# Will this change to a Trainium2 kernel pass its check?

The kernel runs 4 model parts in a row (deberta, fastc, griffin, zamba) on the 8 cores of one Trainium2 chip. It is written with Tile and Bass and kept as a source tree under src/, which a build step joins into one file. The check builds it, runs it in the instruction-level simulator with the race detector on, and compares the outputs with a reference. The source before the change passes.

## The change

~~~diff
--- a/src/common/fold.py
+++ b/src/common/fold.py
@@ -5,23 +5,26 @@
     diag = k.sb(name, [128, n, 128], BF)
     diagonals(k, diag[:], 128, col)
 def jobs(k, out, raw, diag, n_k):
-    def one(kt):
+    def one(kt, act_only=False):
         w, n = raw(), out.shape[2]
         ps = k.ps(BANKS[kt % 2], [128, 512], F32)
         for i, part in enumerate((kt, n_k + kt)):
             k.nc.tensor.matmul(ps[:, :n], lhsT=k[diag][:, part, :], rhs=w[:, part, :], start=i == 0, stop=i == 1)
-        if kt % 2:
+        if kt % 2 or act_only:
             k.nc.scalar.copy(out=out[:, kt, :], in_=ps[:, :n])
         else:
             k.nc.vector.tensor_copy(out=out[:, kt, :], in_=ps[:, :n])
-    return [lambda kt=kt: one(kt) for kt in range(n_k)]
+    return [lambda act_only=False, kt=kt: one(kt, act_only) for kt in range(n_k)]
 def narrow_job(k, out, raw, diag, n_k):
-    def all_tiles():
+    def all_tiles(act_only=False):
         w, n = raw(), out.shape[2]
         ps = k.ps(BANKS[0], [128, n_k, n], F32)
         for kt in range(n_k):
             for i, part in enumerate((kt, n_k + kt)):
                 k.nc.tensor.matmul(ps[:, kt, :], lhsT=k[diag][:, part, :], rhs=w[:, part, :], start=i == 0, stop=i == 1)
-        k.nc.vector.tensor_copy(out=out, in_=ps[:])
+        if act_only:
+            k.nc.scalar.copy(out=out, in_=ps[:])
+        else:
+            k.nc.vector.tensor_copy(out=out, in_=ps[:])
     return all_tiles
 
--- a/src/common/kit.py
+++ b/src/common/kit.py
@@ -24,9 +24,9 @@
         self.nc.scalar.activation(out=self.sb("spare", [128, 1], F32)[:], in_=self["neghalf"][:], func=func)
     def later(self, *jobs):
         self.jobs += jobs
-    def idle(self, count):
+    def idle(self, count, act_only=False):
         for _ in range(min(count, len(self.jobs))):
-            self.jobs.pop(0)()
+            self.jobs.pop(0)(act_only)
     def open(self, *roots, **dsts):
         if self.window:
             self.window.close()
--- a/src/common/norms.py
+++ b/src/common/norms.py
@@ -10,7 +10,8 @@
     nc.vector.tensor_scalar(out=r[:n], in0=var, scalar1=scale, scalar2=eps, op0=ALU.mult, op1=ALU.add)
     nc.gpsimd.tensor_tensor(out=r[:n], in0=r[:n], in1=k["neghalf"][:n], op=ALU.pow)
     return r[:n]
-def layer_stats(k, x, eps, parts=(), add=None, dummies=WARM):
+def layer_stats(k, x, eps, parts=(), add=None, dummies=WARM, jobs=0):
+    k.idle(jobs, True)
     warm.keep(k, WARM_BANK, dummies)
     n, width = x.shape
     st, mv = k.sb("ln_stats", [128, width // CHUNK, 6], F32), k.sb("ln_mv", [128, 2], F32)
--- a/src/fastc/tail.py
+++ b/src/fastc/tail.py
@@ -3,7 +3,7 @@
 from src.fastc.config import D, EPS, OWN
 def run(k):
     x4 = k["f_x4"]
-    mean, rstd = norms.layer_stats(k, x4[:], EPS)
+    mean, rstd = norms.layer_stats(k, x4[:], EPS, dummies=2, jobs=5)
     n, y1 = k.sb("f_n5", [OWN, D], F32), k.sb("y1", [OWN, D])
     norms.affine(k, y1[:], n[:], x4[:], mean, rstd, k["f_gout"][:], k["f_bout"][:])
 
--- a/src/griffin/inproj.py
+++ b/src/griffin/inproj.py
@@ -9,15 +9,15 @@
     channels.expect(k, root, h=k.sb("g_h", [128, KB // 2, 2 * 768])[:], rs=k.sb("g_rs", [1, 768], F32)[:], **more)
 def gather(k):
     nc, y1 = k.nc, k["y1"]
-    (y1T, parts), sq, ss = norms.pair_tile(k, "g_y1T", KB, OWN), k.sb("f_n5", [OWN, BLOCK], F32), k.sb("ln_mv", [128, 2], F32)
+    y1T, sq, ss = k.sb("g_y1T", [128, KB // 2, OWN, 2]), k.sb("f_n5", [OWN, BLOCK], F32), k.sb("ln_mv", [128, 2], F32)
     def evac(lo, ps):
-        for f in range(KB):
-            nc.vector.tensor_copy(out=parts[f], in_=ps[:, f, :])
-    norms.turn(k, Banks(k, [4]), y1[:], KB, evac)
-    k.window.post("h", y1T, repeat="R p k f -> S p k (R f)")
+        nc.vector.tensor_copy(out=y1T[:].rearrange("p k t j -> p k j t"), in_=ps[:].rearrange("p (k j) t -> p k j t", j=2))
+    norms.turn(k, Banks(k, [6]), y1[:], KB, evac)
+    k.window.post("h", y1T[:].rearrange("p k t j -> p k (t j)"), repeat="R p k f -> S p k (R f)")
     nc.scalar.activation(out=sq[:], in_=y1[:], func=AF.Square, accum_out=ss[:OWN, 0:1])
+    k.idle(3, True)
     rstd = norms.rstd_of(k, ss[:OWN, 0:1], OWN, EPS, 1.0 / BLOCK)
-    ps, row = k.ps(5, [128, OWN], F32), k.sb("g_row", [1, OWN], F32)
+    ps, row = k.ps(7, [128, OWN], F32), k.sb("g_row", [1, OWN], F32)
     nc.tensor.matmul(ps[:1], lhsT=rstd, rhs=k["ident32"][:OWN, :OWN], start=True, stop=True)
     nc.vector.tensor_copy(out=row[:], in_=ps[:1])
     k.window.post("rs", row[:], repeat="R p t -> S p (R t)")
--- a/src/schedule.py
+++ b/src/schedule.py
@@ -69,28 +69,28 @@
     f_output.run(k)
     f_conv.run(k)
     g_inputs.fold_weights(k)
+    z_inputs.fold_weights(k)
     f_ffn.second(k, lambda: k.idle(4))
     k.t["y1_part"] = export.rows(k, 1, 96, 512)
     g_inproj.expect(k, k["y1_part"], **z_inproj.destinations(k))
     f_tail.run(k)
 def griffin(k):
-    z_inputs.fold_weights(k)
     g_inproj.gather(k)
     g_inproj.prepare(k)
-    k.idle(8)
+    k.idle(9)
     g_inproj.spread(k)
     g_inproj.residual(k)
     parts = [g_inproj.project(k, half) for half in range(2)]
     k.window.deliver(k["y1"][:])
     k.table(AF.Exp)
-    k.idle(4)
+    k.idle(7)
     sums = [g_recurrent.gates(k, half, banks) for half, banks in enumerate(((0, 1, 2), (3, 6, 7)))]
     for half in range(2):
         g_recurrent.scan(k, half, sums[half], *parts[half])
-    k.idle(2)
+    warm.keep(k, 4, 16)
     for half in range(2):
         g_output.project(k, half)
-        k.idle(2)
+        warm.keep(k, 4, 6)
     export.store(k, 1, k["y1_part"])
     k.t["g_hiddens"] = hiddens = [g_mlp.Hidden(k, half, banks) for banks in [Banks(k, [0, 1, 2, 3])] for half in range(2)]
     hiddens[0].begin()
~~~

## Review

The change moves fold jobs and gather banks 4 and 5 to 6 and 7, and fills g_y1T with one rearranged copy. This read asks in what order src/schedule.py runs the phases around the moved jobs.

~~~text
$ cat -n src/schedule.py | sed -n '1,80p'
1	from contextlib import ExitStack
2	from src.common import consts, export, mlp, warm
3	from src.common.arena import Arena, Banks
4	from src.common.counts import CountSets
5	from src.common.kit import AF, Kit
6	from src.common.stream import Stream
7	from src.deberta import attention as d_attention
8	from src.deberta import inputs as d_inputs
9	from src.deberta import mlp as d_mlp
10	from src.deberta import output as d_output
11	from src.deberta import plan as d_plan
12	from src.deberta import qkv as d_qkv
13	from src.deberta.config import STAGES as D_STAGES
14	from src.fastc import attention as f_attention
15	from src.fastc import conv as f_conv
16	from src.fastc import ffn as f_ffn
17	from src.fastc import inputs as f_inputs
18	from src.fastc import output as f_output
19	from src.fastc import plan as f_plan
20	from src.fastc import qkv as f_qkv
21	from src.fastc import tail as f_tail
22	from src.fastc.config import STAGES as F_STAGES
23	from src.griffin import inproj as g_inproj
24	from src.griffin import inputs as g_inputs
25	from src.griffin import mlp as g_mlp
26	from src.griffin import output as g_output
27	from src.griffin import plan as g_plan
28	from src.griffin import recurrent as g_recurrent
29	from src.griffin.config import STAGES as G_STAGES
30	from src.zamba import inproj as z_inproj
31	from src.zamba import inputs as z_inputs
32	from src.zamba import output as z_output
33	from src.zamba import plan as z_plan
34	from src.zamba import ssd as z_ssd
35	from src.zamba.config import STAGES as Z_STAGES
36	STAGES = D_STAGES + F_STAGES + G_STAGES + Z_STAGES
37	def load_inputs(k):
38	    d_inputs.load(k)
39	    f_inputs.load(k)
40	def load_later_inputs(k):
41	    g_inputs.load(k)
42	    z_inputs.load(k)
43	def build_griffin(k):
44	    k["g_cols_"].build(k, 4)
45	    g_inputs.build(k)
46	def build_zamba(k):
47	    k["z_cols_"].build(k, 6)
48	    z_inputs.build(k)
49	def deberta(k):
50	    d_inputs.turn_x(k)
51	    d_qkv.first(k)
52	    d_attention.run(k, lambda: load_later_inputs(k))
53	    f_inputs.patterns(k)
54	    f_inputs.spread_tables(k)
55	    d_output.run(k)
56	    rest = d_mlp.run(k, lambda: z_inputs.load_steps(k), lambda: f_inputs.turn(k))
57	    z_inputs.patterns(k)
58	    return rest
59	def fastc(k, rest):
60	    y0 = export.rows(k, 0, 96, 768)
61	    f_qkv.expect(k, y0)
62	    def behind_norm():
63	        rest()
64	        f_inputs.build(k)
65	    f_ffn.first(k, lambda: build_griffin(k), behind_norm)
66	    f_qkv.run(k, lambda: build_zamba(k))
67	    f_attention.run(k)
68	    export.store(k, 0, y0)
69	    f_output.run(k)
70	    f_conv.run(k)
71	    g_inputs.fold_weights(k)
72	    f_ffn.second(k, lambda: k.idle(4))
73	    k.t["y1_part"] = export.rows(k, 1, 96, 512)
74	    g_inproj.expect(k, k["y1_part"], **z_inproj.destinations(k))
75	    f_tail.run(k)
76	def griffin(k):
77	    z_inputs.fold_weights(k)
78	    g_inproj.gather(k)
79	    g_inproj.prepare(k)
80	    k.idle(8)
~~~

The lines show z_inputs.fold_weights ran after f_tail.run and g_inproj.gather followed it; the change puts it before f_ffn.second. This search asks for every place in src that queues, drains or defines jobs, since the changed idle passes an argument to each job.

~~~text
$ grep -rnE 'idle\(|later\(|\.jobs|jobs\(|narrow_job|fold_weights|layer_stats' src
src/griffin/inputs.py:29:def fold_weights(k):
src/griffin/inputs.py:31:    k.later(*jobs(k, wf, lambda: k.stream.get("g_yu"), "g_gains", KB))
src/deberta/output.py:17:    mean, rstd = norms.layer_stats(k, y[:], EPS, parts, k["d_xown"][:])
src/deberta/mlp.py:16:    mean, rstd = norms.layer_stats(k, y[:], EPS, parts, k["d_x1"][:], 0)
src/schedule.py:71:    g_inputs.fold_weights(k)
src/schedule.py:72:    f_ffn.second(k, lambda: k.idle(4))
src/schedule.py:77:    z_inputs.fold_weights(k)
src/schedule.py:80:    k.idle(8)
src/schedule.py:86:    k.idle(4)
src/schedule.py:90:    k.idle(2)
src/schedule.py:93:        k.idle(2)
src/schedule.py:103:    k.idle(len(k.jobs))
src/common/kit.py:11:        self.ranks, self.jobs = {}, []
src/common/kit.py:25:    def later(self, *jobs):
src/common/kit.py:26:        self.jobs += jobs
src/common/kit.py:27:    def idle(self, count):
src/common/kit.py:28:        for _ in range(min(count, len(self.jobs))):
src/common/kit.py:29:            self.jobs.pop(0)()
src/common/fold.py:7:def jobs(k, out, raw, diag, n_k):
src/common/fold.py:18:def narrow_job(k, out, raw, diag, n_k):
src/common/softmax.py:22:        self.k, self.nc, self.units, self.jobs, self.counts = k, k.nc, units, jobs, k.counts.take()
src/common/softmax.py:35:                if token in self.jobs:
src/common/softmax.py:36:                    self.multiply(token, self.jobs[token])
src/common/softmax.py:37:                elif token.upper() in self.jobs and token != token.upper():
src/common/softmax.py:38:                    self.take_out(token, self.jobs[token.upper()])
src/common/norms.py:13:def layer_stats(k, x, eps, parts=(), add=None, dummies=WARM):
src/fastc/tail.py:6:    mean, rstd = norms.layer_stats(k, x4[:], EPS)
src/fastc/conv.py:9:    mean, rstd = norms.layer_stats(k, k["f_x2"][:], EPS)
src/fastc/conv.py:33:    mean, rstd = norms.layer_stats(k, ps[:OWN], EPS)
src/fastc/ffn.py:10:    mean, rstd = norms.layer_stats(k, x, EPS)
src/fastc/qkv.py:15:    mean, rstd = norms.layer_stats(k, x1[:OWN], EPS)
src/zamba/inputs.py:1:from src.common.fold import gains, jobs, narrow_job
src/zamba/inputs.py:41:def fold_weights(k):
src/zamba/inputs.py:45:    k.later(*jobs(k, part(CH, CH), lambda: k.stream.get("z_v"), "z_gains", KB))
src/zamba/inputs.py:46:    k.later(*jobs(k, part(2 * CH, 2 * STATE), lambda: k.stream.get("z_pg"), "z_gains", KB))
src/zamba/inputs.py:47:    k.later(narrow_job(k, part(2 * CH + 2 * STATE, HEADS), lambda: k["z_dtw"], "z_gains", KB))
src/zamba/inputs.py:48:    k.later(*jobs(k, part(0, CH), lambda: k.stream.get("z_z"), "z_gains", KB))
~~~

This read asks what norms.turn, pair_tile and layer_stats do with banks and layout.

~~~text
$ cat -n src/common/norms.py | sed -n '1,70p'
1	from src.common import warm
2	from src.common.arena import Span
3	from src.common.kit import AF, ALU, F32
4	CHUNK = 256
5	WARM_BANK, WARM = 3, 9
6	def spans(first, last):
7	    return [Span("ln_stats", 24 * 3, first, last, copies=2), Span("ln_mv", 8, first, last, copies=2), Span("ln_rstd", 4, first, last, copies=2)]
8	def rstd_of(k, var, n, eps, scale=1.0):
9	    nc, r = k.nc, k.sb("ln_rstd", [128, 1], F32)
10	    nc.vector.tensor_scalar(out=r[:n], in0=var, scalar1=scale, scalar2=eps, op0=ALU.mult, op1=ALU.add)
11	    nc.gpsimd.tensor_tensor(out=r[:n], in0=r[:n], in1=k["neghalf"][:n], op=ALU.pow)
12	    return r[:n]
13	def layer_stats(k, x, eps, parts=(), add=None, dummies=WARM):
14	    warm.keep(k, WARM_BANK, dummies)
15	    n, width = x.shape
16	    st, mv = k.sb("ln_stats", [128, width // CHUNK, 6], F32), k.sb("ln_mv", [128, 2], F32)
17	    for lo, ps in parts or ((0, x),):
18	        hi = lo + ps.shape[1]
19	        if parts:
20	            k.nc.vector.tensor_tensor(out=x[:, lo:hi], in0=ps, in1=add[:, lo:hi], op=ALU.add)
21	        for at in range(lo, hi, CHUNK):
22	            k.nc.vector.bn_stats(out=st[:n, at // CHUNK, :], in_=x[:, at : at + CHUNK])
23	    k.nc.vector.bn_aggr(out=mv[:n], in_=st[:n].rearrange("p a b -> p (a b)"))
24	    return mv[:n, 0:1], rstd_of(k, mv[:n, 1:2], n, eps)
25	def normalize(k, out, x, mean, rstd):
26	    k.nc.vector.tensor_scalar(out=out, in0=x, scalar1=mean, scalar2=rstd, op0=ALU.subtract, op1=ALU.mult)
27	def affine(k, out, between, x, mean, rstd, gain, bias):
28	    k.nc.vector.scalar_tensor_tensor(out=between, in0=x, scalar=mean, in1=gain, op0=ALU.subtract, op1=ALU.mult)
29	    k.nc.vector.scalar_tensor_tensor(out=out, in0=between, scalar=rstd, in1=bias, op0=ALU.mult, op1=ALU.add)
30	def turn(k, banks, src, tiles, evac, order=None, groups=1):
31	    n = src.shape[0]
32	    perm = k["ident"][:n, :n] if order is None else order
33	    step, out = -(-tiles // groups), []
34	    for lo in range(0, tiles, step):
35	        hi = min(tiles, lo + step)
36	        ps = banks.take([128, hi - lo, n], src.dtype)
37	        for i in range(lo, hi):
38	            k.nc.tensor.transpose(ps[:, i - lo, :], src[:, i * 128 : (i + 1) * 128], perm)
39	        out.append((lo, ps))
40	    for lo, ps in out:
41	        evac(lo, ps)
42	def pair_tile(k, name, tiles, n):
43	    tile = k.sb(name, [128, tiles // 2, n, 2])
44	    return tile[:].rearrange("p k t j -> p k (t j)"), [tile[:, f // 2, :, f % 2] for f in range(tiles)]
45	def pair_part(tile, f, first, n):
46	    return tile[:, f // 2, :].rearrange("p (t j) -> p t j", j=2)[:, first : first + n, f % 2]
47	def turn_affine(k, banks, src, out, gain, bias, order=None):
48	    outs = out if isinstance(out, list) else [out[:, i, :] for i in range(out.shape[1])]
49	    def evac(lo, ps):
50	        for j in range(ps.shape[1]):
51	            i = lo + j
52	            if lo == 0:
53	                k.nc.vector.tensor_scalar(out=outs[i], in0=ps[:, j, :], scalar1=gain(i), scalar2=bias(i), op0=ALU.mult, op1=ALU.add)
54	            else:
55	                k.nc.scalar.activation(out=outs[i], in_=ps[:, j, :], func=AF.Identity, bias=bias(i), scale=gain(i))
56	    turn(k, banks, src, len(outs), evac, order, 2)
~~~

The diff keeps the element order of g_y1T: feature f lies at pair f//2, slot f%2 in both versions. Open hazards: (a) the folded z weights may be placed over live memory when allocated before f_ffn.second; (b) whether the raw weights are live when the moved jobs read them. This read asks how arena spans, slots and stages are placed.

~~~text
$ cat -n src/common/arena.py | sed -n '1,80p'
1	import random
2	from concourse import bass
3	SBUF_BYTES = 192 * 1024
4	BANK_BYTES = 2048
5	BANKS = 8
6	ALIGN = 32
7	TRIES = 400
8	class Span:
9	    def __init__(self, name, nbytes, first, last=None, copies=1):
10	        self.name, self.first, self.last, self.copies = name, first, last or first, copies
11	        self.nbytes = -(-nbytes // ALIGN) * ALIGN
12	def lay_out(spans, stages):
13	    at = {s: i for i, s in enumerate(stages)}
14	    named = {}
15	    for s in spans:
16	        one = named.setdefault(s.name, (s.nbytes, s.copies, []))
17	        assert one[:2] == (s.nbytes, s.copies) and at[s.first] <= at[s.last], s.name
18	        one[2].append((at[s.first], at[s.last]))
19	    def size(item):
20	        return item[1][0] * item[1][1]
21	    def life(item):
22	        return sum(b - a + 1 for a, b in item[1][2])
23	    seed = random.Random(1)
24	    for _ in range(TRIES):
25	        by_size, by_life, noise = seed.uniform(0.5, 2.5), seed.uniform(0, 3), seed.uniform(0, 1)
26	        order = sorted(named.items(), key=lambda x: -(size(x) ** by_size) * life(x) ** by_life * seed.uniform(1 - noise / 2, 1 + noise))
27	        plan, peak = place(order)
28	        if peak <= SBUF_BYTES:
29	            return plan
30	    use = [sum(size(item) for item in named.items() if any(a <= i <= b for a, b in item[1][2])) // 1024 for i in range(len(stages))]
31	    raise AssertionError(f"no plan fits: KB used by stage are {dict(zip(stages, use))}")
32	def place(items):
33	    placed, plan = [], {}
34	    for name, (nbytes, copies, lives) in items:
35	        size = nbytes * copies
36	        busy = sorted((o, o + n) for o, n, other in placed if any(x <= b and a <= y for a, b in lives for x, y in other))
37	        off = 0
38	        for lo, hi in busy:
39	            if off + size <= lo:
40	                break
41	            off = max(off, hi)
42	        placed.append((off, size, lives))
43	        plan[name] = (off, nbytes, copies)
44	    return plan, max(o + n for o, n, _ in placed)
45	class Arena:
46	    def __init__(self, tc, stack, spans, stages):
47	        self.plan = lay_out(spans, stages)
48	        self.turn = {}
49	        self.sbuf = stack.enter_context(tc.tile_pool(name="arena", bufs=1))
50	        self.psum = stack.enter_context(tc.tile_pool(name="banks", bufs=1, space=bass.MemoryType.PSUM))
51	    def sb(self, name, shape, dtype):
52	        off, nbytes, copies = self.plan[name]
53	        i = self.turn.get(name, 0)
54	        self.turn[name] = i + 1
55	        return self.sbuf.tile(shape, dtype, name=f"{name}_{i}", tag=f"{name}_{i}", offset=off + nbytes * (i % copies))
56	    def ps(self, bank, shape, dtype):
57	        i = self.turn["bank"] = self.turn.get("bank", 0) + 1
58	        return self.psum.tile(shape, dtype, name=f"ps{i}", tag=f"ps{i}", offset=bank * BANK_BYTES)
59	class Banks:
60	    def __init__(self, kit, banks, width=1):
61	        self.kit, self.banks, self.width, self.i = kit, banks, width, 0
62	    def take(self, shape, dtype):
63	        bank = self.banks[self.i % len(self.banks)]
64	        self.i += 1
65	        return self.kit.ps(bank, shape, dtype)
~~~

This read asks which tile z_inputs.fold_weights allocates and what its jobs read.

~~~text
$ cat -n src/zamba/inputs.py | sed -n '1,60p'
1	from src.common.fold import gains, jobs, narrow_job
2	from src.common.kit import AF, ALU, F32
3	from src.common.taps import diagonals
4	from src.common.stream import Bundle
5	from src.zamba.config import CH, COLS, HEADS, KB, STATE, TAPS, TILES, TOKENS
6	from src.zamba.plan import columns
7	from src.zamba.ssd import ROWS
8	FAR = -1.0e30
9	def load(k):
10	    k.t["z_cols_"] = cols = columns(k)
11	    small = Bundle(k, "z_small")
12	    cols.load(k, small)
13	    small.dma_start(out=k.sb("z_skip16", [128, HEADS])[:], in_=k.ins["zamba_skip"].partition_broadcast(128))
14	    small.start()
15	def load_steps(k):
16	    tiny = Bundle(k, "z_tiny", k.nc.gpsimd)
17	    tiny.dma_start(out=k.sb("z_dtw", [128, 2 * KB, HEADS])[:], in_=k.ins["zamba_w_dt"].rearrange("(k p) n -> p k n", p=128))
18	    tiny.start()
19	def patterns(k):
20	    nc = k.nc
21	    mask = k.sb("z_mask", [128, 128])
22	    nc.gpsimd.memset(mask[:], 0.0)
23	    nc.gpsimd.affine_select(out=mask[:], in_=mask[:], pattern=[[1, 128]], compare_op=ALU.is_ge, fill=FAR, base=0, channel_multiplier=-1)
24	    sel = k.sb("z_sel", [ROWS, HEADS, 128])
25	    nc.gpsimd.memset(sel[:], 0.0)
26	    for q in range(0, ROWS, 32):
27	        nc.gpsimd.tensor_copy(out=sel[q : q + HEADS], in_=k["ident"][:HEADS, :HEADS].unsqueeze(2).broadcast_to([HEADS, HEADS, 128]))
28	    nc.gpsimd.memset(k.sb("z_run3", [ROWS, TOKENS])[:], 0.0)
29	    nc.gpsimd.memset(k.sb("z_one", [HEADS, TOKENS], F32)[:], 1.0)
30	def build(k):
31	    nc, cols = k.nc, k["z_cols_"]
32	    nc.vector.tensor_copy(out=k.sb("z_skip", [128, HEADS], F32)[:], in_=k["z_skip16"][:])
33	    diagonals(k, k.sb("z_dskip", [128, HEADS, 128])[:], 128, lambda h: k["z_skip"][:, h : h + 1])
34	    gains(k, "z_gains", 2 * KB, lambda i: cols.at("g_a", i))
35	    diag = k.sb("z_diag", [128, TILES, TAPS, 128])
36	    for i in range(TILES):
37	        diagonals(k, diag[:, i], 128, lambda j: cols.at(f"taps{i}", j))
38	    neg = k.sb("z_negA", [HEADS, 1], F32)
39	    nc.scalar.activation(out=neg[:], in_=cols.at("a_log"), func=AF.Exp)
40	    nc.vector.tensor_scalar(out=neg[:], in0=neg[:], scalar1=-1.0, scalar2=None, op0=ALU.mult)
41	def fold_weights(k):
42	    wf = k.sb("z_wf", [128, KB, COLS])
43	    def part(at, n):
44	        return wf[:, :, at : at + n]
45	    k.later(*jobs(k, part(CH, CH), lambda: k.stream.get("z_v"), "z_gains", KB))
46	    k.later(*jobs(k, part(2 * CH, 2 * STATE), lambda: k.stream.get("z_pg"), "z_gains", KB))
47	    k.later(narrow_job(k, part(2 * CH + 2 * STATE, HEADS), lambda: k["z_dtw"], "z_gains", KB))
48	    k.later(*jobs(k, part(0, CH), lambda: k.stream.get("z_z"), "z_gains", KB))
~~~

This read asks which stages the zamba plan gives to its folded weights, gains and raw weights.

~~~text
$ cat -n src/zamba/plan.py | sed -n '1,80p'
1	from src.common import rms
2	from src.common.arena import Span
3	from src.common.columns import Columns, row, rows_of
4	from src.common.kit import ds
5	from src.common.stream import Load
6	from src.zamba.config import CH, COLS, D, HEADS, INNER, KB, PAD, STATE, TAPS, TILES, TOKENS
7	ROW = TOKENS * 2
8	def spans():
9	    s = Span
10	    out = [
11	        s("z_h", KB * ROW, "f.end", "z.ssd"), s("z_ss8", 2 * ROW, "f.end", "z.proj"), s("z_x", 2 * ROW, "z.proj", "z.out"), s("z_wf", KB * COLS * 2, "g.in", "z.ssd"), s("z_gains", 2 * KB * 256, "f.qkv", "z.ssd"),
12	        s("z_diag", TAPS * TILES * 256, "f.qkv", "z.conv"), s("z_mask", 256, "d.end", "z.ssd"), s("z_sel", HEADS * 256, "d.end", "z.ssd"), s("z_run3", ROW, "d.end", "z.ssd"), s("z_dskip", HEADS * 256, "f.qkv", "z.ssd"), s("z_one", 4 * TOKENS, "d.end", "z.ssd"),
13	        s("z_negA", 4, "f.qkv", "z.ssd"), s("z_skip", 4 * HEADS, "f.qkv"), s("z_dtw", 2 * KB * HEADS * 2, "d.mlp", "z.in"), s("z_skip16", 2 * HEADS, "d.out", "f.qkv"),
14	        s("z_gz", 2 * HEADS * ROW, "z.conv", "z.ssd"), s("z_gzo", 2 * HEADS * ROW, "z.conv", "z.ssd"), s("z_t", 2 * ROW, "z.conv", copies=3), s("z_th", 2 * ROW, "z.conv", copies=3), s("z_rest", 2 * ROW, "z.conv"), s("z_mid", ROW, "z.conv"), s("z_u", TILES * (TOKENS + PAD + 1) * 2, "z.proj", "z.conv"),
15	        s("z_uc", TILES * ROW, "z.conv", "z.ssd"), s("z_dt", 2 * ROW, "z.proj", "z.ssd", copies=4), s("z_run", 64, "z.conv", "z.ssd"),
16	        s("z_G", 384 * 2, "z.conv", "z.ssd"), s("z_fade", HEADS * 384 * 2, "z.conv", "z.ssd"), s("z_link", HEADS * 384 * 2, "z.conv", "z.ssd"),
17	        s("z_vd", 2 * HEADS * 256, "z.conv", "z.ssd"), s("z_mg", HEADS * 512, "z.ssd", copies=2), s("z_mo", HEADS * 256, "z.ssd", "z.out", copies=2),
18	        s("z_part", 8 * ROW, "z.out", copies=2), s("z_got", 8 * ROW, "z.proj", "z.end", copies=2), s("z_xrows", 2 * ROW, "z.ssd", "z.end"), s("y3", ROW, "z.out", "z.end", copies=2), s("y3_all", 2 * D, "g.end", "z.end", copies=2), s("zo_ss8", ROW, "z.proj", "z.end", copies=2),
19	    ]
20	    out += Columns.spans("z_cols", 16 + TAPS * TILES + HEADS + 2, "d.out", "f.qkv", "z.end")
21	    return out + rms.spans("z", TOKENS, "g.end", "z.ssd") + rms.spans("zo", TOKENS // 2, "z.ssd", "z.end", wide=HEADS, sums=2)
22	def columns(k):
23	    def v(name):
24	        return k.ins["zamba_" + name]
25	    group = (k.rank("sync") // 4) * STATE
26	    at = [k.rank("sync") * CH + i * 128 for i in range(HEADS)] + [group + INNER, group + INNER + 2 * STATE]
27	    entries = [("g_a", rows_of(v("g_a")))] + [(f"taps{i}", [(0, v("taps")[:, ds(c, 128)])]) for i, c in enumerate(at)]
28	    return Columns("z_cols", entries + [("g_o", rows_of(v("g_o"))), ("dt_bias", row(v("dt_bias"))), ("a_log", row(v("a_log")))])
29	def loads(k):
30	    every = slice(None)
31	    def tiles(name):
32	        return k.ins["zamba_" + name].rearrange("(k p) n -> p k n", p=128)
33	    z, u, group = tiles("w_z"), tiles("w_u"), (k.rank("sync") // 4) * STATE
34	    pg = [((every, every, slice(i * STATE, (i + 1) * STATE)), u[:, :, ds(group + INNER + 2 * i * STATE, STATE)]) for i in range(2)]
35	    out = [
36	        Load("z_v", [128, 2 * KB, CH], [((every,) * 3, u[:, :, ds(k.rank("sync") * CH, CH)])], "f.out", "z.in"),
37	        Load("z_z", [128, 2 * KB, CH], [((every,) * 3, z)], "f.out", "z.ssd"),
38	        Load("z_pg", [128, 2 * KB, 2 * STATE], pg, "f.out", "z.in"),
39	    ]
40	    return out + [Load("z_wo", [128, HEADS, D], [((every,) * 3, tiles("w_o"))], "z.proj", "z.out")]
~~~

z_wf keeps its span from g.in to z.ssd in the plan. This read asks where the callback of f_ffn.second is passed.

~~~text
$ cat -n src/fastc/ffn.py | sed -n '1,60p'
1	from src.common import norms
2	from src.common.arena import Banks
3	from src.common.kit import AF, ALU, F32
4	from src.common.matmul import pieces
5	from src.common.mlp import CHUNK, Block, feed_forward
6	from src.fastc.config import D, EPS, KD, KF, OWN
7	def block(k, i, x, row, out, between, meanwhile=None):
8	    nc, cols = k.nc, k["f_cols_"]
9	    n, hT, hid = k.sb("f_n", [OWN, D]), k.sb("f_hT", [128, KD, OWN]), k.sb(f"f_hid{i}", [128, KF, OWN])
10	    mean, rstd = norms.layer_stats(k, x, EPS)
11	    norms.normalize(k, n[:], x, mean, rstd)
12	    norms.turn_affine(k, Banks(k, [4, 5]), n[:], hT, lambda f: cols.at(f"g_f{i}", f), lambda f: cols.at(f"b_f{i}", f))
13	    if meanwhile:
14	        meanwhile()
15	    parts = pieces(k, (0,), OWN, D)
16	    def up(kt, c):
17	        return k.stream.get(f"f_up{i}{c // 2}")[:, kt, c % 2 * CHUNK : (c % 2 + 1) * CHUNK]
18	    body = Block(f"f_up{i}", up, [k.stream.get(f"f_up{i}{c}") for c in range(2)], lambda m: k.stream.get(f"f_dn{i}{m // 8}")[:, m % 8, :], KD, KF, AF.Silu, k[f"f_bups{i}"], (row,))
19	    feed_forward(k, body, parts, hT, hid, (1, 2, 3), (6, 7), between)
20	    nc.vector.scalar_tensor_tensor(out=out, in0=parts[0][1], scalar=0.5, in1=x, op0=ALU.mult, op1=ALU.add)
21	def first(k, between, meanwhile):
22	    block(k, 1, k["y0"][:, :D], k["f_bf1"], k.sb("f_x1", [128, D], F32)[:OWN], between, meanwhile)
23	def second(k, between):
24	    block(k, 2, k["f_x3"][:], k["f_bf2"], k.sb("f_x4", [OWN, D], F32)[:], between)
~~~

This read asks which fastc tiles live at f.ffn2 and f.end and could lie where z_wf lies.

~~~text
$ cat -n src/fastc/plan.py | sed -n '1,70p'
1	from src.common import norms, softmax, vectors
2	from src.common.arena import Span
3	from src.common.columns import Columns, row, rows_of
4	from src.common.stream import Load
5	from src.fastc.config import D, FF, HD, KD, KF, OWN, TAPS, TOKENS, WIN
6	GAINS = {"gout": "g_out", "bout": "b_out"}
7	ROWS = {"bf1": "b_f1down", "bo": "b_o", "bpw2": "b_pw2", "bf2": "b_f2down"}
8	def spans():
9	    s = Span
10	    out = [
11	        s("f_n", D * 2, "f.ffn1", "f.end", copies=2), s("f_hT", KD * WIN * 2, "f.ffn1", "f.end", copies=2),
12	        s("f_bup1", FF // 4 * 2, "d.in", "f.ffn1"), s("f_bup2", FF // 4 * 2, "d.in", "f.ffn2"), s("f_hid1", KF * OWN * 2, "f.ffn1"), s("f_hid2", KF * OWN * 2, "f.ffn2"),
13	        s("f_x1", D * 4, "f.ffn1", "f.out"),
14	        s("f_hall", KD * TOKENS * 2, "f.ffn1", "f.attn"), s("f_edge", D * 4, "f.ffn1", "f.out"),
15	        s("f_cs", 6 * 32 * 2, "d.in", "d.out", copies=2), s("f_cs4", 6 * 128 * 2, "d.out", "d.end", copies=2), s("f_C", TOKENS * 2, "d.end", "f.qkv"), s("f_S", TOKENS * 2, "d.end", "f.qkv"),
16	        s("f_sign", 8, "d.out", "d.end"), s("f_mask", 40, "d.out", "f.conv"), s("f_side", 8, "d.out", "f.conv"),
17	        s("f_perm", WIN * 2, "d.out", "f.conv"), s("f_diag", TAPS * KD * 256, "f.ffn1", "f.conv"),
18	        s("f_rot", 384 * 4, "f.qkv", copies=4), s("f_qT", TOKENS, "f.qkv", "f.attn", copies=2), s("f_kT", TOKENS * 2, "f.qkv", "f.attn"),
19	        s("f_va", 6 * HD * 2, "f.qkv", "f.attn"), s("f_mix", 8 * WIN * 2, "f.attn", "f.out"), s("f_mixr", 8 * WIN * 2, "f.ffn1", "f.out"),
20	        s("f_x2", D * 4, "f.out", "f.ffn2"), s("f_sig", KD * WIN * 4, "f.conv"), s("f_uT", KD * WIN * 2, "f.conv"),
21	        s("f_sT", KD * OWN * 2, "f.conv"), s("f_cv", D * 4, "f.conv"), s("f_x3", D * 4, "f.conv", "f.end"),
22	        s("f_x4", D * 4, "f.end"), s("f_n5", D * 4, "f.end", copies=2), s("y1", D * 2, "f.end", "g.scan"),
23	    ]
24	    out += vectors.spans("f", {n: D for n in GAINS} | {"rows1": len(ROWS) * D}, "d.in", "f.end")
25	    out += Columns.spans("f_cols", 87, "d.in", "d.end", "f.end")
26	    return out + softmax.spans("f.attn", "f.attn", 384) + norms.spans("f.ffn1", "f.end")
27	def columns(ins):
28	    def v(name):
29	        return ins["fastc_" + name]
30	    def swap(x):
31	        return x[32:64], x[0:32]
32	    entries = [(n, rows_of(v(n))) for n in ("g_f1", "b_f1", "g_a", "b_a", "g_c", "b_c", "b_pw1", "g_dw", "b_dw", "g_f2", "b_f2")]
33	    entries.append(("taps", [(0, v("taps").rearrange("j (f w) -> (j f) w", w=128))]))
34	    entries += [("bv", row(v("b_v"))), ("bqk", row(v("b_q"), v("b_k"))), ("bsw", row(*swap(v("b_q")), *swap(v("b_k"))))]
35	    return Columns("f_cols", entries)
36	def loads(ins):
37	    every = slice(None)
38	    def tiles(name):
39	        return ins["fastc_" + name].rearrange("(k p) n -> p k n", p=128)
40	    def whole(name, shape, src, when, until):
41	        return Load(name, shape, [((every,) * len(shape), src)], when, until)
42	    def ffn(i, when, until):
43	        up, down = tiles(f"w_f{i}up"), tiles(f"w_f{i}down")
44	        out = [whole(f"f_up{i}{c}", [128, KD, 1024], up[:, :, c * 1024 : (c + 1) * 1024], when, until) for c in range(FF // 1024)]
45	        return out + [whole(f"f_dn{i}{c}", [128, 8, D], down[:, c * 8 : (c + 1) * 8, :], when, until) for c in range(KF // 8)]
46	    wq, wk, wv = tiles("w_q"), tiles("w_k"), tiles("w_v")
47	    parts = [wq, wk, wq[:, :, 32:64], wq[:, :, 0:32], wk[:, :, 32:64], wk[:, :, 0:32], wv]
48	    pieces, c = [], 0
49	    for ap in parts:
50	        pieces.append(((every, every, slice(c, c + ap.shape[2])), ap))
51	        c += ap.shape[2]
52	    wo = ins["fastc_w_o"].rearrange("(h e) n -> e h n", e=HD)
53	    mid = [
54	        Load("f_qkv", [128, KD, c], pieces, "d.end", "f.attn"), whole("f_wo", [64, 8, D], wo, "d.end", "f.out"),
55	        whole("f_pw1", [128, KD, 1024], tiles("w_pw1"), "d.end", "f.conv"), whole("f_pw2", [128, KD, D], tiles("w_pw2"), "d.end", "f.conv"),
56	    ]
57	    return ffn(1, "d.out", "f.ffn1") + mid + ffn(2, "f.qkv", "f.ffn2")
~~~

f_n5 spans f.end alone, z_wf spans g.in to z.ssd, so the plan may stack them. This read asks how often feed_forward calls between.

~~~text
$ cat -n src/common/mlp.py | sed -n '1,70p'
1	from src.common.arena import Span
2	from src.common.kit import BF, F32
3	from src.common.matmul import narrow
4	from src.common.vectors import add_row
5	CHUNK = 512
6	TILES = CHUNK // 128
7	ACTS = 3
8	def spans(first, last):
9	    return [Span("mlp_act", 2 * CHUNK, first, last, copies=ACTS)]
10	class Block:
11	    def __init__(self, name, up, ups, down, n_k, n_m, func, up_row, rows):
12	        self.name, self.up, self.ups, self.down, self.n_k, self.n_m = name, up, ups, down, n_k, n_m
13	        self.func, self.up_row, self.rows = func, up_row, rows
14	def feed_forward(k, b, parts, hT, hid, wide, turned, between=None):
15	    first(k, b, hT, hid, [k.ps(i, [128, CHUNK], F32) for i in wide], [k.ps(i, [128, TILES, hT.shape[2]], BF) for i in turned])
16	    if between:
17	        between()
18	    narrow(k, parts, lambda m: hid[:, m, :], b.down, b.n_m, b.rows)
19	def first(k, b, hT, hid, wide, turned):
20	    nc, n, chunks = k.nc, hT.shape[2], b.n_m // TILES
21	    acts = [k.sb("mlp_act", [128, CHUNK], BF) for _ in range(ACTS)]
22	    counts, done = k.counts.take(), {}
23	    acted, turns, copied = {}, {}, {}
24	    with k.tc.tile_critical(name=b.name, done=done):
25	        for c in range(chunks + 1):
26	            if c < chunks:
27	                ps, act = wide[c % len(wide)], acts[c % ACTS]
28	                counts.wait("pe", acted.get(c - len(wide)))
29	                add_row(k, ps[:n], b.up_row(c), start=True)
30	                for kt in range(b.n_k):
31	                    inst = nc.tensor.matmul(ps[:n], lhsT=hT[:, kt, :], rhs=b.up(kt, c), start=False, stop=kt == b.n_k - 1)
32	                counts.wait("act", counts.tick("pe", inst))
33	                acted[c] = counts.tick("act", nc.scalar.activation(out=act[:n], in_=ps[:n], func=b.func))
34	            if c:
35	                ps, act = turned[c % len(turned)], acts[(c - 1) % ACTS]
36	                counts.wait("pe", acted[c - 1])
37	                counts.wait("pe", copied.get(c - 1 - len(turned)))
38	                for i in range(TILES):
39	                    inst = nc.tensor.transpose(ps[:, i, :], act[:n, i * 128 : (i + 1) * 128], k["ident"][:n, :n])
40	                counts.wait("dve", counts.tick("pe", inst))
41	                copied[c - 1] = counts.tick("dve", nc.vector.tensor_copy(out=hid[:, (c - 1) * TILES : c * TILES, :], in_=ps[:]))
42	        done.update(counts.done([hT, hid, *acts, *wide, *turned, *b.ups, k["pick"], k["ident"], b.up_row(0)[0]]))
~~~

feed_forward calls between once, so idle(4) takes the four g jobs; idle(5) in the tail then takes zamba jobs, which write z_wf in f.end, one stage ahead of its span. This search asks what Tile says of tiles placed by offset that overlap.

~~~text
$ grep -rnE 'overlap|offset=|released|manual_schedule' docs
(library or docs, not printed)
~~~

The docs search pointed to docs/trainium-docs/programming-models/02-tile.md lines 48 to 71. This read asks what a tile over another tile's bytes waits for.

~~~text
$ cat -n docs/trainium-docs/programming-models/02-tile.md | sed -n '44,90p'
(library or docs, not printed)
~~~

02-tile.md showed that a tile's first write waits for the last use of tiles written earlier on its bytes; whether the plan stacks f_n5 and z_wf is open. This search asks where src takes or uses z_wf, f_n5 and ln_stats.

~~~text
$ grep -rnE 'z_wf|f_n5|ln_mv|ln_stats|ln_rstd' src
src/griffin/inproj.py:12:    (y1T, parts), sq, ss = norms.pair_tile(k, "g_y1T", KB, OWN), k.sb("f_n5", [OWN, BLOCK], F32), k.sb("ln_mv", [128, 2], F32)
src/common/norms.py:7:    return [Span("ln_stats", 24 * 3, first, last, copies=2), Span("ln_mv", 8, first, last, copies=2), Span("ln_rstd", 4, first, last, copies=2)]
src/common/norms.py:9:    nc, r = k.nc, k.sb("ln_rstd", [128, 1], F32)
src/common/norms.py:16:    st, mv = k.sb("ln_stats", [128, width // CHUNK, 6], F32), k.sb("ln_mv", [128, 2], F32)
src/fastc/tail.py:7:    n, y1 = k.sb("f_n5", [OWN, D], F32), k.sb("y1", [OWN, D])
src/fastc/plan.py:22:        s("f_x4", D * 4, "f.end"), s("f_n5", D * 4, "f.end", copies=2), s("y1", D * 2, "f.end", "g.scan"),
src/zamba/inproj.py:17:    accumulate(k.nc, ps[:n], [(k["z_wf"][:, f, at : at + n], k["z_h"][:, f, :]) for f in range(KB)])
src/zamba/inputs.py:42:    wf = k.sb("z_wf", [128, KB, COLS])
src/zamba/plan.py:11:        s("z_h", KB * ROW, "f.end", "z.ssd"), s("z_ss8", 2 * ROW, "f.end", "z.proj"), s("z_x", 2 * ROW, "z.proj", "z.out"), s("z_wf", KB * COLS * 2, "g.in", "z.ssd"), s("z_gains", 2 * KB * 256, "f.qkv", "z.ssd"),
~~~

The search showed z_wf read in src/zamba/inproj.py line 17, f_n5 taken in tail.py and gather, and ln_mv in norms.py and gather. The offsets of the arena were not computed and stay open.

## Verdict

1. The change runs five jobs at the head of layer_stats in f_tail.run and three in gather. The four g jobs are gone in f_ffn.second, so each of these writes z_wf.
2. Placement: src/zamba/plan.py line 11 keeps z_wf from g.in to z.ssd. arena.place lets it share bytes with tiles that end in f.end, among them f_n5, ln_stats, ln_mv and ln_rstd. Before, the first z_wf write came at idle(8), after the tail and gather had written those tiles.
3. Now ln_stats, ln_mv, ln_rstd and f_n5 are written after z_wf. By 02-tile.md line 48, such a write on shared bytes waits for the last use of z_wf, the product at zamba/inproj.py line 17. That product reads z_h, which likely depends on y1, which the waiting write helps to make. That is a cycle.
4. Whether the seeded layout stacks them was not computed; this is open. Sharing is likely, as f_n5 lives in one stage.
5. g_y1T keeps its order: feature 2k+j goes to slot j of pair k.
6. z_v and z_pg last to z.in, z_z to z.ssd, so the raw weights are live.
7. Step 3 weighs most: deadlock.

Forecast: deadlock.

## The check

~~~text
tile_stack_deberta_fastc_griffin_zamba.py: 50 modules, 1981 lines
E   concourse.bass_interp.DeadlockException: Deadlock detected!
E   Tile z_wf_0_2721 (needed by I-2881, InstTensorCopy from src/common/fold.py:14) is waiting for a slot of tag 'z_wf_0' (without tag= or offset=, a tile's tag is its name) of pool 'arena' (bufs=1); live tiles on the bytes of that tag's free slots: f_x4_0_2722.
E   Tile ps107_2886 (needed by I-2887, InstMatmult from src/common/fold.py:12) is waiting for a slot of tag 'ps107' (without tag= or offset=, a tile's tag is its name) of pool 'banks' (bufs=1); live tiles on the bytes of that tag's free slots: ps105_2878.
E   If tiles on the same bytes must be live at the same time, give one of them other bytes, for example with offset= or a larger ring window.
Core 0 deadlocked waiting for tile slot z_wf_0_2721 (space=SB, bytes=2629632, tag=Some("z_wf_0_arena_97")) in I-2881
Core 0 deadlocked waiting for tile slot ps107_2886 (space=PSUM, bytes=262144, tag=Some("ps107_banks_100")) in I-2887
(cores stuck: [0]; every core's waits and its program are in check.log)
1 failed
~~~

## Finding the cause

The check answered with a deadlock at the build: z_wf_0_2721, needed by I-2881 at fold.py line 14, waits on f_x4_0_2722, whose bytes it shares, as the early jobs came before the end of f_x4. This search asks which waits the log lists for the stuck core.

~~~text
$ grep -rnE 'f_x4|z_wf|f_n5|waiting|I-288[0-9]' check.log
4:Core 0, ins I-2885, InstTensorCopy from src/common/fold.py:14 deadlocked waiting for instruction I-2881, InstTensorCopy from src/common/fold.py:14 to start in instruction I-2885
5:Core 0, ins I-2888, InstMatmult from src/common/fold.py:12 deadlocked waiting for instruction I-2887, InstMatmult from src/common/fold.py:12 to start in instruction I-2888
6:Core 0, ins I-2889, InstTensorCopy from src/common/fold.py:14 deadlocked waiting for instruction I-2888, InstMatmult from src/common/fold.py:12 to complete in instruction I-2889
7:Core 0, ins I-2889, InstTensorCopy from src/common/fold.py:14 deadlocked waiting for instruction I-2885, InstTensorCopy from src/common/fold.py:14 to start in instruction I-2889
8:Core 0, ins I-2891, InstMatmult from src/common/fold.py:12 deadlocked waiting for instruction I-2888, InstMatmult from src/common/fold.py:12 to start in instruction I-2891
9:Core 0, ins I-2892, InstMatmult from src/common/fold.py:12 deadlocked waiting for instruction I-2891, InstMatmult from src/common/fold.py:12 to start in instruction I-2892
10:Core 0, ins I-2893, InstTensorCopy from src/common/fold.py:14 deadlocked waiting for instruction I-2892, InstMatmult from src/common/fold.py:12 to complete in instruction I-2893
11:Core 0, ins I-2893, InstTensorCopy from src/common/fold.py:14 deadlocked waiting for instruction I-2889, InstTensorCopy from src/common/fold.py:14 to start in instruction I-2893
12:Core 0, ins I-2895, InstMatmult from src/common/fold.py:12 deadlocked waiting for instruction I-2892, InstMatmult from src/common/fold.py:12 to start in instruction I-2895
13:Core 0, ins I-2895, InstMatmult from src/common/fold.py:12 deadlocked waiting for instruction I-2887, InstMatmult from src/common/fold.py:12 to start in instruction I-2895
14:Core 0, ins I-2896, InstMatmult from src/common/fold.py:12 deadlocked waiting for instruction I-2895, InstMatmult from src/common/fold.py:12 to start in instruction I-2896
15:Core 0, ins I-2897, InstTensorCopy from src/common/fold.py:14 deadlocked waiting for instruction I-2896, InstMatmult from src/common/fold.py:12 to complete in instruction I-2897
16:Core 0, ins I-2897, InstTensorCopy from src/common/fold.py:14 deadlocked waiting for instruction I-2893, InstTensorCopy from src/common/fold.py:14 to start in instruction I-2897
17:Core 0, ins I-2899, InstMatmult from src/common/warm.py:12 deadlocked waiting for instruction I-2896, InstMatmult from src/common/fold.py:12 to start in instruction I-2899
18:Core 0, ins I-2900, InstMatmult from src/common/warm.py:12 deadlocked waiting for instruction I-2899, InstMatmult from src/common/warm.py:12 to start in instruction I-2900
19:Core 0, ins I-2911, InstTensorScalarPtr from src/common/norms.py:29 deadlocked waiting for instruction I-2881, InstTensorCopy from src/common/fold.py:14 to start in instruction I-2911
[cut]
~~~

This search asks whether the Tile page on deadlocks says when a byte wait counts from, the call of tile or the first write.

~~~text
$ grep -rnE 'first write|Deadlock|deadlock' docs/trainium-docs/programming-models/02-tile.md
(library or docs, not printed)
~~~

The log lines show I-2911, the first affine at norms.py line 29, waiting for I-2881, the fold copy, to start, while I-2881 wants f_x4 gone from its bytes. The Tile page puts the wait at the first write. Does a z_wf span that begins in f.end end the cycle, and does the layout still fit?

The message names z_wf_0_2721, needed by I-2881 (the copy at src/common/fold.py line 14), and f_x4_0_2722 as the live tile on its bytes. src/zamba/plan.py line 11 begins z_wf in g.in, and src/fastc/plan.py line 22 gives f_x4 to f.end, so Arena may stack them. The change queues the z jobs before f_ffn.second and passes jobs=5 in src/fastc/tail.py, which runs z_v jobs before the tail has read f_x4. The copy I-2881 then needs f_x4 freed, yet the affine read of f_x4 at norms.py line 29 (I-2911) waits for I-2881 to start. Before the change the first z_wf write came in griffin, after the tail. The plan was not moved with the jobs: src/zamba/plan.py line 11 still begins z_wf in g.in.

~~~diff
--- a/src/zamba/plan.py
+++ b/src/zamba/plan.py
@@ -8,7 +8,7 @@
 def spans():
     s = Span
     out = [
-        s("z_h", KB * ROW, "f.end", "z.ssd"), s("z_ss8", 2 * ROW, "f.end", "z.proj"), s("z_x", 2 * ROW, "z.proj", "z.out"), s("z_wf", KB * COLS * 2, "g.in", "z.ssd"), s("z_gains", 2 * KB * 256, "f.qkv", "z.ssd"),
+        s("z_h", KB * ROW, "f.end", "z.ssd"), s("z_ss8", 2 * ROW, "f.end", "z.proj"), s("z_x", 2 * ROW, "z.proj", "z.out"), s("z_wf", KB * COLS * 2, "f.end", "z.ssd"), s("z_gains", 2 * KB * 256, "f.qkv", "z.ssd"),
         s("z_diag", TAPS * TILES * 256, "f.qkv", "z.conv"), s("z_mask", 256, "d.end", "z.ssd"), s("z_sel", HEADS * 256, "d.end", "z.ssd"), s("z_run3", ROW, "d.end", "z.ssd"), s("z_dskip", HEADS * 256, "f.qkv", "z.ssd"), s("z_one", 4 * TOKENS, "d.end", "z.ssd"),
         s("z_negA", 4, "f.qkv", "z.ssd"), s("z_skip", 4 * HEADS, "f.qkv"), s("z_dtw", 2 * KB * HEADS * 2, "d.mlp", "z.in"), s("z_skip16", 2 * HEADS, "d.out", "f.qkv"),
         s("z_gz", 2 * HEADS * ROW, "z.conv", "z.ssd"), s("z_gzo", 2 * HEADS * ROW, "z.conv", "z.ssd"), s("z_t", 2 * ROW, "z.conv", copies=3), s("z_th", 2 * ROW, "z.conv", copies=3), s("z_rest", 2 * ROW, "z.conv"), s("z_mid", ROW, "z.conv"), s("z_u", TILES * (TOKENS + PAD + 1) * 2, "z.proj", "z.conv"),
~~~

The check should pass: z_wf no longer shares bytes with f_x4, f_n5 or the ln tiles, and tiles that end in f.ffn2 have their last use before the tail. The risk left is that the layout finds no plan within 192 KB, or that a tile used outside its stage now lands on z_wf.

~~~text
tile_stack_deberta_fastc_griffin_zamba.py: 50 modules, 1981 lines
Relative error of output 0 in the simulator: 3.490e-03
Relative error of output 1 in the simulator: 4.746e-03
Relative error of output 2 in the simulator: 7.046e-03
Relative error of output 3 in the simulator: 8.130e-03
1 passed
~~~

## Why

The change runs five zamba fold jobs at the head of layer_stats in f_tail.run, before the tail reads f_x4, while src/zamba/plan.py still began the span of z_wf in g.in. The layout could therefore put z_wf on bytes of f_x4, which lives in f.end, and the message shows that it did. Tile's scheduler stopped the build: the fold copy I-2881 waited for z_wf's slot with f_x4 live there, and I-2911, the affine step at norms.py line 29 that reads f_x4, waited for I-2881 to start. Beginning the span in f.end was the sole edit, and the check passed. The runs do not isolate why I-2911 waited. In these runs the build failed with z_wf first written before its span began, and the check passed when the span had begun by that write.

Read before the verdict: src/schedule.py:1-80, src/common/norms.py:1-70, src/common/arena.py:1-80, src/zamba/inputs.py:1-60, src/zamba/plan.py:1-80, src/fastc/ffn.py:1-60, src/fastc/plan.py:1-70, src/common/mlp.py:1-70, docs/trainium-docs/programming-models/02-tile.md:44-90.
